# Will this change to a Trainium2 kernel pass its check?

The kernel runs 3 model parts in a row (sdxl, openelm, qwen317) on the 8 cores of one Trainium2 chip. It is written with Tile and Bass and kept as a source tree under src/, which a build step joins into one file. The check builds it, runs it in the instruction-level simulator with the race detector on, and compares the outputs with a reference. The source before the change passes.

## The change

~~~diff
--- a/src/schedule.py
+++ b/src/schedule.py
@@ -3,7 +3,7 @@
 from src.common.stream import Stream
 from src.openelm import attn as e_attn, ffn as e_ffn, hand_over, loads as e_loads, plan as e_plan, qkv as e_qkv, tables
 from src.qwen317 import ffn as q_ffn, intake as q_intake, loads as q_loads, plan as q_plan
-from src.sdxl import attn, cross_kv, ffn, loads as s_loads, plan as s_plan, qkv, rows
+from src.sdxl import attn, ffn, loads as s_loads, plan as s_plan, qkv, rows
 STEPS = ["setup", "s_self", "s_ckv", "s_mix", "s_oproj", "s_cq", "s_rows", "s_ag", "s_ffn", "s_rs", "e_in", "e_kv", "e_attn", "e_ag", "e_ffn", "e_rs",
          "q_in", "q_ag", "q_ffn", "q_rs", "q_sum", "end"]
 def plan(k):
@@ -25,7 +25,6 @@
         setup.load(k)
         attn.run(k)
         attn.exchange(k)
-        cross_kv.run(k)
         stream.go("wco", "gate", "up", hold=["opR", "ckR", "cvR"])
         rows.run(k)
         ffn.gather(k)
--- a/src/sdxl/attn.py
+++ b/src/sdxl/attn.py
@@ -38,7 +38,15 @@
         for kt in range(4):
             inst = s.pe.eng.transpose(pt[:, kt, 128 * j:128 * j + 128], t["P"][:, u % 4, 128 * kt:128 * kt + 128], t["ident"][:, :])
         self.turned[u] = s.pe.did(inst)
-        if j:
+        if hd == 4:
+            lane, cols = (s.act, s.dve)[j], slice(128 * j, 128 * j + 128)
+            n = lane.take(s.pe, self.turned[u], t["PT"][:, 0, :, cols], pt[:, :, cols])
+            s.ready(lane, n, s.k.pair[1])
+            if j:
+                self.put[hd] = lane, n
+            else:
+                s.pe.wait(lane, n)
+        elif j:
             lane = s.dve if hd % 2 else s.act
             if hd >= 2:
                 lane.wait(s.pe, self.mixed)
@@ -68,6 +76,7 @@
             if slots[-1] == 2:
                 lane = (s.dve, s.act)[(n + m) % 2]
                 used[lane.name] = lane, lane.take(s.pe, s.pe.did(inst), t[f"opS{m}"][:, a:a + width], ps[:, 0:width])
+                s.ready(*used[lane.name], s.k.pair[t.uses["attn"][f"out{m}"][n] // 2])
         for lane, n in used.values():
             s.ready(lane, n, t[f"opS{m}"])
 def run(k):
@@ -82,25 +91,27 @@
             heads.scores(u)
             if u < 4:
                 warm(s, 1 + u % 2, "attn")
-            source.go(0 if u < 4 else 2 if u == 6 else 4)
+            source.go((0, 0, 0, 0, 3, 3, 2, 3, 3, 2)[u])
             heads.normalize(u - 1)
             heads.turn(u - 2)
             if u == 6:
                 heads.mix(0)
         heads.normalize(9)
         put = source.take()
+        warm(s, 3, "attn")
         heads.turn(8)
         heads.mix(1)
         heads.turn(9)
-        s.pe.wait(s.act, max(put, heads.exp[9], heads.mixes[1]))
-        heads.project(0, (0, 1))
+        s.pe.wait(s.act, max(put, heads.exp[9]))
+        heads.project(0, (0,))
         heads.mix(2)
-        heads.project(1, (0, 1))
+        s.ready(s.act, heads.mixes[2], k.pair[2])
+        heads.project(0, (1,))
         heads.project(0, (2,))
-        heads.project(1, (2,))
+        heads.project(1, (0, 1, 2))
         s.finished(s.pe, "qT", "kTo", "kTr", "vo", "vr", "P", "PT", "ident", "mixS", "s_wo", "memT", "s_wckv")
-        s.finished(s.act, "P", "PT", "mixS", "st2", *k.pair)
-        s.finished(s.dve, "P", "PT", "st2", *k.pair)
+        s.finished(s.act, "P", "PT", "mixS", "st2")
+        s.finished(s.dve, "P", "PT", "st2")
 def exchange(k):
     t = k.t
     send_groups(k, [(sums_to_owners(t["opR"], [t["opS0"], t["opS1"]], 2), [t["opR"][:]]), cross_kv.sends(k)])
--- a/src/sdxl/cross_kv.py
+++ b/src/sdxl/cross_kv.py
@@ -1,17 +1,14 @@
 from src.common.arena import BF16
-from src.common.fold import add_row, halves
-from src.common.order import section
 from src.sdxl.config import CKV, KT_MEM
 RUN = 4
 def turn(s, half):
     t, n = s.k.t, KT_MEM // 2
-    ps = t.bank("ln1", "mem", half).bitcast(BF16).rearrange("p (k n) -> p k n", k=n)
+    ps = t.bank("qkv", "mem", half).bitcast(BF16).rearrange("p (k n) -> p k n", k=n)
     for i in range(n):
         g, j = divmod(n * half + i, RUN)
         first = 128 * RUN * g + j
         inst = s.pe.eng.transpose(ps[:, i, :], t["mem"][:, first:128 * RUN * (g + 1):RUN], t["ident"][:, :])
-    m = s.pe.did(inst)
-    return lambda: s.act.take(s.pe, m, t["memT"][:, n * half:n * half + n, :], ps)
+    s.act.take(s.pe, s.pe.did(inst), t["memT"][:, n * half:n * half + n, :], ps)
 class Products:
     def __init__(self, s):
         self.s, self.i = s, 0
@@ -27,17 +24,6 @@
         n = self.s.act.take(self.s.pe, self.made, self.s.k.t["ckvS"][:, :], self.ps)
         self.s.ready(self.s.act, n, self.s.k.t["ckvS"])
         return n
-def spread(s, i, pair):
-    n, lane = add_row(s, pair, s.k.t["rows6"][:, 2 + i, :], alone=True), (s.dve, s.act)[i % 2]
-    return lane, lane.take(s.pe, n, halves(s.k.t["norm4"][:, i, :]), pair[:, :, 0:320])
-def run(k):
-    t = k.t
-    with section(k, "spread_rows") as s:
-        for i in range(4):
-            spread(s, i, t.pair_of("cross_kv", "rows", i))
-        s.finished(s.pe, "rows6", "lanes2")
-        s.finished(s.act, "norm4", *k.pair)
-        s.finished(s.dve, "norm4", *k.pair)
 def sends(k):
     t = k.t
     return [(t[dst][:], t["ckvS"][:, CKV * i:CKV * i + CKV], "repeat", "R p f -> S p R f", {}) for i, dst in enumerate(("ckR", "cvR"))], [t["ckR"][:], t["cvR"][:]]
--- a/src/sdxl/ln1.py
+++ b/src/sdxl/ln1.py
@@ -2,7 +2,6 @@
 from src.common.consts import turn_vectors, vec
 from src.common.kernel import Act, Alu
 from src.common.warm import warm
-from src.sdxl import cross_kv
 from src.sdxl.config import EPS
 def stats(s, x, st, bn):
     dve = s.dve
@@ -40,13 +39,9 @@
     t, st, dve = s.k.t, s.k.t["st1"], s.dve
     s.act.eng.preload_act_table_set("natural_log_exp_and_others")
     copy = turn_vectors(s, 0, t.bank("ln1", "vectors"))
-    warm(s, 5, "ln1")
-    put_mem = cross_kv.turn(s, 0)
-    found = []
-    for j in range(2):
-        found.append(rstd(s, st[:, 4 * j:4 * j + 4], stats(s, t[f"x{j}"], st[:, 4 * j:4 * j + 4], st[:, 8 + 24 * j:32 + 24 * j].rearrange("p (a b) -> p a b", b=6))))
-        if j == 0:
-            put_mem()
+    warm(s, 10, "ln1")
+    found = [rstd(s, st[:, 4 * j:4 * j + 4], stats(s, t[f"x{j}"], st[:, 4 * j:4 * j + 4], st[:, 8 + 24 * j:32 + 24 * j].rearrange("p (a b) -> p a b", b=6)))
+             for j in range(2)]
     normed = []
     for j in range(2):
         dve.wait(s.act, found[j])
@@ -55,7 +50,5 @@
     copied = copy()
     dve.wait(dve, copied)
     s.act.wait(dve, copied)
-    ready = turn(s, normed)
-    cross_kv.turn(s, 1)()
-    return ready
+    return turn(s, normed)
 
--- a/src/sdxl/loads.py
+++ b/src/sdxl/loads.py
@@ -8,10 +8,10 @@
     out = {"x": []}
     for j in range(2):
         out["x"].append((t[f"x{j}"], t[f"x{j}"][:, :], x[bass.ds(half * 256 + 128 * j, 128), :]))
-    out["x"] += [(t["mem"], t["mem"][:, a:a + 1024], ins["sdxl_mem"][:, a:a + 1024]) for a in (0, 1024)]
     out["qkv"] = [(t["s_w" + n], t["s_w" + n][:].rearrange("p (g j) n -> p g j n", j=2), runs(ins["sdxl_w_" + n], 5, 2)) for n in "kvq"]
-    out["ckv"] = [(t["s_wckv"], t["s_wckv"][:, i].rearrange("p (g j) n -> p g j n", j=RUN), runs(ins[n], KT_MEM // RUN, RUN))
-                  for i, n in enumerate(("sdxl_w_ck", "sdxl_w_cv"))]
+    out["ckv"] = [(t["mem"], t["mem"][:], ins["sdxl_mem"][:, :])]
+    out["ckv"] += [(t["s_wckv"], t["s_wckv"][:, i].rearrange("p (g j) n -> p g j n", j=RUN), runs(ins[n], KT_MEM // RUN, RUN))
+                   for i, n in enumerate(("sdxl_w_ck", "sdxl_w_cv"))]
     wo, dst = ins["sdxl_w_o"], t["s_wo"]
     out["wo"] = [(dst, dst[:, 0:2, :], tiles(wo[0:256, :])), (dst, dst[0:64, 2, :], wo[256:320, :])]
     for n in ("cq", "co"):
--- a/src/sdxl/plan.py
+++ b/src/sdxl/plan.py
@@ -1,11 +1,11 @@
 from src.common.arena import F32, BF16
 BANKS = {
-    "ln1": [("turned", (0, 1, 2), ()), ("vectors", (7,), ()), ("spare", (6,), ()), ("mem", (5, 3), ())],
-    "qkv": [("spare", (6,), ()), ("k", (4, 5, 6), ("spare",)), ("v", (7, 0), ()), ("q", (1, 2, 3), ())],
+    "ln1": [("turned", (0, 1, 2), ()), ("vectors", (7,), ()), ("spare", (6,), ())],
+    "qkv": [("spare", (6,), ()), ("k", (4, 5, 6), ("spare",)), ("v", (7, 0), ()), ("q", (1, 2, 3), ()), ("mem", (4, 5), ("k",))],
     "attn": [("scores", (0, 1), ()), ("turned", (2, 3), ()), ("mixed", (4, 5, 4), ()), ("spare", (7,), ()), ("product", (6,), ()),
              ("out0", (0, 1, 7), ("scores", "spare")), ("out1", (3, 5, 6), ("turned", "mixed", "product"))],
-    "cross_kv": [("rows", tuple(range(8)), ())],
-    "rows": [("sums", (0, 1), ()), ("small", (2,), ()), ("turned", (3,), ()), ("vectors", (7,), ()), ("spare", (6,), ())],
+    "rows": [("sums", (0, 1), ()), ("spread", (2, 3, 4, 5, 6, 7, 2, 3), ()), ("vectors", (4,), ("spread",)), ("small", (2,), ("spread",)),
+             ("turned", (3,), ("spread",)), ("spare", (6,), ("spread",))],
     "cross": [("keys_turned", (7, 6), ()), ("queries", (4, 5), ()), ("queries_turned", (6,), ("keys_turned",)), ("scores", (0, 1, 2), ()),
               ("turned", (0, 1, 2), ("scores",)), ("spare", (3,), ()), ("mixed", (6, 7), ("queries_turned", "keys_turned")), ("next", (4, 5), ("queries",))],
     "ffn": [("spare", (7,), ()), ("ring", tuple(range(8)), ("spare",))],
@@ -28,7 +28,7 @@
     ("resid", 133376, [128, 640], F32, "s_oproj", "end"),
     ("rows6", 166912, [2, 6, 640], BF16, "setup", "s_rows"),
     ("row_down", 135936, [2, 640], BF16, "setup", "e_in"),
-    ("norm4", 161792, [128, 4, 640], BF16, "s_ckv", "s_rows"),
+    ("norm4", 161792, [128, 4, 640], BF16, "s_rows", "s_rows"),
     ("xg", 199680, [128, 640], F32, "s_rows", "s_rows"),
     ("opR", 37120, [64, 8, 640], BF16, "s_self", "s_oproj"),
     ("ckR", 141312, [128, 8, 160], BF16, "s_self", "s_rows"),
--- a/src/sdxl/qkv.py
+++ b/src/sdxl/qkv.py
@@ -2,7 +2,7 @@
 from src.common.matmul import accumulate
 from src.common.order import section
 from src.common.warm import warm
-from src.sdxl import ln1
+from src.sdxl import cross_kv, ln1
 from src.sdxl.config import HALF, HEADS, SCALE, SLOTS
 def run(k):
     t = k.t
@@ -11,7 +11,6 @@
         s.finished(pool, "kTo")
         pool.did(pool.eng.memset(t["kTo"][64:128, 2, :], 0.0))
         ready = ln1.run(s)
-        mem_put = act.n
         warm(s, 2, "qkv")
         hT = lambda kk: t["hT"][:, kk, :]
         def project(what, i, m, n, lhs, rhs, lane, out, scale=None):
@@ -22,15 +21,20 @@
             project("k", i, m, HALF, lambda kk: t["s_wk"][:, kk, cols], hT, (act, dve)[i % 2], t["kTo"][0:m, i, :])
         s.ready(act, act.n, t["kTo"])
         s.ready(dve, dve.n, t["kTo"])
+        keys = act.n, dve.n
         for j in range(2):
             project("v", j, 128, 64 * HEADS, lambda kk: t["hT"][:, kk, 128 * j:128 * j + 128], lambda kk: t["s_wv"][:, kk, :],
                     (dve, act)[j], t["vo"][:, j, :])
         s.ready(act, act.n, t["vo"])
         s.ready(dve, dve.n, t["vo"])
-        s.pe.wait(act, mem_put)
         for i, m in enumerate(SLOTS):
+            if i == 2:
+                s.pe.wait(act, keys[0])
+                s.pe.wait(dve, keys[1])
+                cross_kv.turn(s, 0)
             cols = slice(128 * i, 128 * i + m)
             project("q", i, m, HALF, lambda kk: t["s_wq"][:, kk, cols], hT, (dve, act)[i % 2], t["qT"][0:m, i, :], SCALE)
+        cross_kv.turn(s, 1)
         s.finished(s.pe, "s_wq", "s_wk", "s_wv", "hT", "xn0", "xn1", "ident", "vstage0", "mem")
         s.finished(act, "qT", "hT", "st1", "vecs0", "epsc", "memT", *k.pair)
         s.finished(dve, "qT", "hT", "st1", "vecs0", "x0", "x1", "xn0", "xn1", *k.pair)
--- a/src/sdxl/rows.py
+++ b/src/sdxl/rows.py
@@ -1,5 +1,5 @@
 from src.common.consts import turn_vectors
-from src.common.fold import halves, layer_norm, project, start_from, turn
+from src.common.fold import add_row, halves, layer_norm, project, start_from, turn
 from src.common.order import section
 from src.common.warm import warm
 from src.sdxl import cross
@@ -10,6 +10,18 @@
     t = s.k.t
     n = layer_norm(s, sums, n, t["norm4"][:, 2 * i, :], t["norm4"][:, 2 * i + 1, :], t["xg"], xn, t["stl"], t.bank("rows", "small"), "rows", EPS)
     return turn(s, xn, n, out, t.bank("rows", "turned")), keep(s, sums)
+def spread(s):
+    t, put = s.k.t, []
+    for i in range(4):
+        pair, lane = t.pair_of("rows", "spread", i), (s.dve, s.act)[i % 2]
+        if i == 3:
+            s.pe.wait(*put[0])
+        n = add_row(s, pair, t["rows6"][:, 2 + i, :], alone=True)
+        put.append((lane, lane.take(s.pe, n, halves(t["norm4"][:, i, :]), pair[:, :, 0:320])))
+    s.pe.wait(*put[1])
+    copied = turn_vectors(s, 1, t.bank("rows", "vectors"))()
+    s.pe.wait(*put[3])
+    return copied
 def add_partial(s, pair):
     t, counts = s.k.t, []
     for b in range(2):
@@ -23,10 +35,11 @@
 def run(k):
     t = k.t
     with section(k, "rows") as s:
-        copied = turn_vectors(s, 1, t.bank("rows", "vectors"))()
         sums = t.pair_of("rows", "sums")
+        start_from(s, sums, t["xr"], t["ident"], t["rows6"][:, 0, :])
+        copied = spread(s)
+        s.pe.wait(s.dve, copied)
         warm(s, 6, "rows")
-        start_from(s, sums, t["xr"], t["ident"], t["rows6"][:, 0, :])
         n = add_partial(s, sums)
         n, kept = norm(s, sums, n, 0, t["c_xn"], t["h2T"])
         cross.turn_keys(s, copied)
~~~

## Review

The change moves the calls of the memory transposes from ln1.py to qkv.py, drops the spread_rows section and rewrites the waits of attn. Which lines of the current src/sdxl/attn.py order the bank reuse among scores, turned, mixed and out?

~~~text
$ cat -n src/sdxl/attn.py | sed -n '1,80p'
1	from src.common.arena import BF16
2	from src.common.consts import make_pairs
3	from src.common.exchange import send_groups, sums_to_owners
4	from src.common.order import section
5	from src.common.softmax import divide, exponentials, minus_max
6	from src.common.warm import warm
7	from src.sdxl import cross_kv
8	from src.sdxl.config import SLOTS
9	class Heads:
10	    def __init__(self, s):
11	        self.s = s
12	        self.exp, self.norm, self.turned, self.put, self.mixes = {}, {}, {}, {}, {}
13	    def cols(self, u):
14	        st = self.s.k.t["st2"]
15	        return st[:, 3 * u:3 * u + 1], st[:, 3 * u + 1:3 * u + 2], st[:, 3 * u + 2:3 * u + 3]
16	    def scores(self, u):
17	        s, t = self.s, self.s.k.t
18	        hd, j = u // 2, u % 2
19	        i, rows = hd // 2, slice(64 * (hd % 2), 64 * (hd % 2) + 64)
20	        ps, (nmax, tot, _) = t.bank("attn", "scores", u % 2), self.cols(u)
21	        if u > 1:
22	            s.pe.wait(s.act, self.exp[u - 2])
23	        for half, keys in enumerate((t["kTo"], t["kTr"])):
24	            inst = s.pe.eng.matmul(ps[:, 256 * half:256 * half + 256], t["qT"][rows, i, 128 * j:128 * j + 128], keys[rows, i, :], start=True, stop=True)
25	        n = minus_max(s, s.pe.did(inst), ps, nmax)
26	        if u >= 4:
27	            s.act.wait(s.pe, self.turned[u - 4])
28	        self.exp[u] = exponentials(s, n, [ps], [t["P"][:, u % 4, :]], nmax, tot)
29	    def normalize(self, u):
30	        _, tot, inv = self.cols(u)
31	        self.norm[u] = divide(self.s, self.exp[u], [self.s.k.t["P"][:, u % 4, :]], tot, inv)
32	    def turn(self, u):
33	        s, t, hd, j = self.s, self.s.k.t, u // 2, u % 2
34	        pt = t.bank("attn", "turned", hd % 2).bitcast(BF16).rearrange("p (k n) -> p k n", k=4)
35	        s.pe.wait(s.dve, self.norm[u])
36	        if hd >= 2:
37	            s.pe.wait(*self.put[hd - 2])
38	        for kt in range(4):
39	            inst = s.pe.eng.transpose(pt[:, kt, 128 * j:128 * j + 128], t["P"][:, u % 4, 128 * kt:128 * kt + 128], t["ident"][:, :])
40	        self.turned[u] = s.pe.did(inst)
41	        if j:
42	            lane = s.dve if hd % 2 else s.act
43	            if hd >= 2:
44	                lane.wait(s.pe, self.mixed)
45	            self.put[hd] = lane, lane.take(s.pe, self.turned[u], t["PT"][:, hd % 2], pt)
46	    def mix(self, i):
47	        s, t, m = self.s, self.s.k.t, SLOTS[i]
48	        heads = range(2 * i, 2 * i + m // 64)
49	        for hd in heads:
50	            s.pe.wait(*self.put[hd])
51	        mp = t.bank("attn", "mixed", i)[:, 0:256]
52	        for kt in range(4):
53	            v = (t["vo"], t["vr"])[kt // 2][:, kt % 2, :]
54	            for hd in heads:
55	                p = 64 * (hd % 2)
56	                inst = s.pe.eng.matmul(mp[p:p + 64, :], v[:, 64 * hd:64 * hd + 64], t["PT"][:, hd % 2, kt, :], start=kt == 0, stop=kt == 3)
57	        self.mixed = s.pe.did(inst)
58	        order = lambda ap, axes: ap.rearrange(f"p ({axes}) -> p r m t", r=8, m=2)
59	        self.mixes[i] = s.act.take(s.pe, self.mixed, order(t["mixS"][0:m, i, :], "m r t"), order(mp[0:m, :], "r m t"))
60	    def project(self, m, slots):
61	        s, t, used = self.s, self.s.k.t, {}
62	        for n, ps in enumerate(t.banks("attn", f"out{m}")):
63	            a, width = 512 * n, min(512, 1280 - 512 * n)
64	            for i in slots:
65	                s.pe.wait(s.act, self.mixes[i])
66	                rows = SLOTS[i]
67	                inst = s.pe.eng.matmul(ps[:, 0:width], t["mixS"][0:rows, i, 128 * m:128 * m + 128], t["s_wo"][0:rows, i, a:a + width], start=i == 0, stop=i == 2)
68	            if slots[-1] == 2:
69	                lane = (s.dve, s.act)[(n + m) % 2]
70	                used[lane.name] = lane, lane.take(s.pe, s.pe.did(inst), t[f"opS{m}"][:, a:a + width], ps[:, 0:width])
71	        for lane, n in used.values():
72	            s.ready(lane, n, t[f"opS{m}"])
73	def run(k):
74	    with section(k, "attn") as s:
75	        make_pairs(s)
76	        heads, source = Heads(s), cross_kv.Products(s)
77	        heads.scores(0)
78	        heads.scores(1)
79	        warm(s, 8, "attn")
80	        heads.normalize(0)
~~~

The same file continues past line 80 with the run function that the change edits. Which order do the current exp, mix, turn and project steps follow on the tensor engine?

~~~text
$ cat -n src/sdxl/attn.py | sed -n '80,130p'
80	        heads.normalize(0)
81	        for u in range(2, 10):
82	            heads.scores(u)
83	            if u < 4:
84	                warm(s, 1 + u % 2, "attn")
85	            source.go(0 if u < 4 else 2 if u == 6 else 4)
86	            heads.normalize(u - 1)
87	            heads.turn(u - 2)
88	            if u == 6:
89	                heads.mix(0)
90	        heads.normalize(9)
91	        put = source.take()
92	        heads.turn(8)
93	        heads.mix(1)
94	        heads.turn(9)
95	        s.pe.wait(s.act, max(put, heads.exp[9], heads.mixes[1]))
96	        heads.project(0, (0, 1))
97	        heads.mix(2)
98	        heads.project(1, (0, 1))
99	        heads.project(0, (2,))
100	        heads.project(1, (2,))
101	        s.finished(s.pe, "qT", "kTo", "kTr", "vo", "vr", "P", "PT", "ident", "mixS", "s_wo", "memT", "s_wckv")
102	        s.finished(s.act, "P", "PT", "mixS", "st2", *k.pair)
103	        s.finished(s.dve, "P", "PT", "st2", *k.pair)
104	def exchange(k):
105	    t = k.t
106	    send_groups(k, [(sums_to_owners(t["opR"], [t["opS0"], t["opS1"]], 2), [t["opR"][:]]), cross_kv.sends(k)])
~~~

Lines 33 to 57 show PT indexed by head modulo 2, and mix reading PT for heads 2*i upward; lines 92 to 94 put turn(8) ahead of mix(1). Hazards named: the new copy of head 4 into PT index 0 ahead of mix(1), the memory load order, the bank orders of qkv and rows. How does order.py define ready, finished and wait?

~~~text
$ cat -n src/common/order.py | sed -n '1,80p'
1	from contextlib import contextmanager
2	from concourse import mybir
3	class Lane:
4	    def __init__(self, name, eng, sem):
5	        self.name, self.eng, self.sem = name, eng, sem
6	        self.start()
7	    def start(self):
8	        self.n, self.seen = 0, {}
9	    def did(self, inst):
10	        inst.then_inc(self.sem, 1)
11	        self.n += 1
12	        return self.n
13	    def wait(self, lane, n=None):
14	        n = lane.n if n is None else n
15	        if self.seen.get(lane.name, 0) < n:
16	            self.eng.wait_ge(lane.sem, n)
17	            self.seen[lane.name] = n
18	    def copy(self, out, src, scale=None):
19	        if self.name == "act":
20	            return self.did(self.eng.copy(out, src) if scale is None else self.eng.activation(out, src, mybir.ActivationFunctionType.Copy, scale=scale))
21	        if scale is None:
22	            return self.did(self.eng.tensor_copy(out, src))
23	        return self.did(self.eng.tensor_scalar(out=out, in0=src, scalar1=scale, scalar2=None, op0=mybir.AluOpType.mult))
24	    def take(self, pe, n, out, src, scale=None):
25	        self.wait(pe, n)
26	        return self.copy(out, src, scale)
27	class Section:
28	    def __init__(self, k, done):
29	        self.k, self.done, self.last = k, done, []
30	        self.pe, self.act, self.dve, self.pool = (k.lanes[n] for n in ("pe", "act", "dve", "pool"))
31	        for lane in k.lanes.values():
32	            lane.start()
33	    def ready(self, lane, n, *tensors):
34	        self.done.setdefault((lane.sem, n), []).extend(t[:] for t in tensors)
35	    def finished(self, lane, *tensors):
36	        self.last.append((lane, [self.k.t[t] if isinstance(t, str) else t for t in tensors]))
37	    def close(self):
38	        for lane, tensors in self.last:
39	            self.ready(lane, lane.n, *tensors)
40	@contextmanager
41	def section(k, name):
42	    done = {}
43	    with k.tc.tile_critical(name=name, done=done):
44	        s = Section(k, done)
45	        yield s
46	        s.close()
~~~

The attn lines did show the order of scores, turns, mixes and projections on the tensor engine; the placement of PT and the lives of the tiles were not shown. At which offsets and for which steps do PT, mem, memT, norm4 and the other sdxl tiles live?

~~~text
$ cat -n src/sdxl/plan.py | sed -n '1,75p'
1	from src.common.arena import F32, BF16
2	BANKS = {
3	    "ln1": [("turned", (0, 1, 2), ()), ("vectors", (7,), ()), ("spare", (6,), ()), ("mem", (5, 3), ())],
4	    "qkv": [("spare", (6,), ()), ("k", (4, 5, 6), ("spare",)), ("v", (7, 0), ()), ("q", (1, 2, 3), ())],
5	    "attn": [("scores", (0, 1), ()), ("turned", (2, 3), ()), ("mixed", (4, 5, 4), ()), ("spare", (7,), ()), ("product", (6,), ()),
6	             ("out0", (0, 1, 7), ("scores", "spare")), ("out1", (3, 5, 6), ("turned", "mixed", "product"))],
7	    "cross_kv": [("rows", tuple(range(8)), ())],
8	    "rows": [("sums", (0, 1), ()), ("small", (2,), ()), ("turned", (3,), ()), ("vectors", (7,), ()), ("spare", (6,), ())],
9	    "cross": [("keys_turned", (7, 6), ()), ("queries", (4, 5), ()), ("queries_turned", (6,), ("keys_turned",)), ("scores", (0, 1, 2), ()),
10	              ("turned", (0, 1, 2), ("scores",)), ("spare", (3,), ()), ("mixed", (6, 7), ("queries_turned", "keys_turned")), ("next", (4, 5), ("queries",))],
11	    "ffn": [("spare", (7,), ()), ("ring", tuple(range(8)), ("spare",))],
12	    "sum": [("sums", (6, 7), ()), ("spare", (4,), ())],
13	}
14	REGIONS = [
15	    ("s_wq", 0, [128, 10, 320], BF16, "setup", "s_self"),
16	    ("s_wk", 6400, [128, 10, 320], BF16, "setup", "s_self"),
17	    ("s_wv", 12800, [128, 10, 320], BF16, "setup", "s_self"),
18	    ("s_wckv", 19200, [128, 2, 16, 160], BF16, "setup", "s_self"),
19	    ("s_wo", 29440, [128, 3, 1280], BF16, "setup", "s_self"),
20	    *((f"opS{m}", 47360 + 2560 * m, [128, 1280], BF16, "s_self", "s_mix") for m in range(2)),
21	    ("s_wcq", 60160, [128, 10, 1280], BF16, "setup", "s_cq"),
22	    ("s_wco", 85760, [128, 10, 1280], BF16, "setup", "s_rows"),
23	    ("s_wg", 0, [128, 10, 640], BF16, "s_mix", "s_ffn"),
24	    ("s_wu", 12800, [128, 10, 640], BF16, "s_mix", "s_ffn"),
25	    ("s_wdn", 111360, [128, 5, 1280], BF16, "s_mix", "s_ffn"),
26	    ("permS", 130304, [128, 128], BF16, "setup", "e_in"),
27	    ("stl", 132352, [128, 20], F32, "s_rows", "s_rows"),
28	    ("resid", 133376, [128, 640], F32, "s_oproj", "end"),
29	    ("rows6", 166912, [2, 6, 640], BF16, "setup", "s_rows"),
30	    ("row_down", 135936, [2, 640], BF16, "setup", "e_in"),
31	    ("norm4", 161792, [128, 4, 640], BF16, "s_ckv", "s_rows"),
32	    ("xg", 199680, [128, 640], F32, "s_rows", "s_rows"),
33	    ("opR", 37120, [64, 8, 640], BF16, "s_self", "s_oproj"),
34	    ("ckR", 141312, [128, 8, 160], BF16, "s_self", "s_rows"),
35	    ("cvR", 143872, [128, 8, 160], BF16, "s_self", "s_rows"),
36	    ("h3Ra", 146432, [128, 8, 320], BF16, "s_ag", "s_ffn"),
37	    ("h3Rb", 151552, [128, 8, 320], BF16, "s_ag", "s_ffn"),
38	    ("rsR", 156672, [128, 8, 640], BF16, "s_rs", "e_in"),
39	    ("y0R", 166912, [128, 8, 640], BF16, "s_ffn", "end"),
40	    *((f"x{j}", 156672 + 2560 * j, [128, 1280], BF16, "setup", "s_self") for j in range(2)),
41	    *((f"xn{j}", 161792 + 2560 * j, [128, 1280], BF16, "s_self", "s_self") for j in range(2)),
42	    ("st1", 132608, [128, 64], F32, "s_self", "s_self"),
43	    ("st2", 132864, [128, 30], F32, "s_self", "s_self"),
44	    ("hT", 177152, [128, 10, 256], BF16, "s_self", "s_self"),
45	    ("qT", 187392, [128, 3, 256], BF16, "s_self", "s_self"),
46	    ("kTo", 188928, [128, 3, 256], BF16, "s_self", "s_self"),
47	    ("kTr", 190464, [128, 3, 256], BF16, "s_self", "s_self"),
48	    ("vo", 192000, [128, 2, 320], BF16, "s_self", "s_self"),
49	    ("vr", 193280, [128, 2, 320], BF16, "s_self", "s_self"),
50	    ("P", 194560, [128, 4, 512], BF16, "s_self", "s_self"),
51	    ("PT", 198656, [128, 2, 4, 256], BF16, "s_self", "s_self"),
52	    ("mixS", 202752, [128, 3, 256], BF16, "s_self", "s_self"),
53	    ("xr", 204800, [128, 640], BF16, "setup", "s_oproj"),
54	    ("mem", 111360, [128, 2048], BF16, "setup", "s_self"),
55	    ("memT", 115456, [128, 16, 128], BF16, "s_self", "s_self"),
56	    ("ckvS", 146432, [128, 320], BF16, "s_self", "s_mix"),
57	    ("ckT", 179712, [128, 10, 128], BF16, "s_rows", "s_rows"),
58	    ("c_xn", 182272, [128, 640], BF16, "s_rows", "s_rows"),
59	    ("h2T", 183552, [128, 10, 64], BF16, "s_rows", "s_rows"),
60	    ("cq", 184832, [128, 640], BF16, "s_rows", "s_rows"),
61	    ("cqT", 186112, [128, 10, 64], BF16, "s_rows", "s_rows"),
62	    ("cmT", 187392, [128, 10, 64], BF16, "s_rows", "s_rows"),
63	    ("cP", 194560, [128, 10, 128], BF16, "s_rows", "s_rows"),
64	    ("cPT", 197120, [128, 10, 128], BF16, "s_rows", "s_rows"),
65	    ("stc", 132864, [128, 32], F32, "s_rows", "s_rows"),
66	    ("f_xn", 177152, [128, 640], BF16, "s_rows", "s_rows"),
67	    ("h3S", 178432, [128, 10, 64], BF16, "s_rows", "s_ag"),
68	    ("hid", 187392, [128, 5, 512], BF16, "s_ffn", "s_ffn"),
69	    ("gel", 192512, [128, 2, 512], BF16, "s_ffn", "s_ffn"),
70	    *((f"rsS{m}", 194560 + 2560 * m, [128, 1280], BF16, "s_ffn", "s_rs") for m in range(4)),
71	    ("y0", 204800, [128, 640], BF16, "e_in", "end"),
72	]
~~~

plan.py line 51 gives PT shape [128, 2, 4, 256], so heads 2 and 4 share index 0. The attn lines left open when the mem transfer is issued under the new loads list, since it moves from the x group to the ckv group. In which order does schedule.py start the load groups relative to the sections?

~~~text
$ cat -n src/schedule.py | sed -n '1,75p'
1	from src.common import consts, setup
2	from src.common.order import section
3	from src.common.stream import Stream
4	from src.openelm import attn as e_attn, ffn as e_ffn, hand_over, loads as e_loads, plan as e_plan, qkv as e_qkv, tables
5	from src.qwen317 import ffn as q_ffn, intake as q_intake, loads as q_loads, plan as q_plan
6	from src.sdxl import attn, cross_kv, ffn, loads as s_loads, plan as s_plan, qkv, rows
7	STEPS = ["setup", "s_self", "s_ckv", "s_mix", "s_oproj", "s_cq", "s_rows", "s_ag", "s_ffn", "s_rs", "e_in", "e_kv", "e_attn", "e_ag", "e_ffn", "e_rs",
8	         "q_in", "q_ag", "q_ffn", "q_rs", "q_sum", "end"]
9	def plan(k):
10	    for table in (consts.REGIONS, s_plan.REGIONS, e_plan.REGIONS, q_plan.REGIONS):
11	        k.t.place_all(table)
12	    for table in (s_plan.BANKS, e_plan.BANKS, q_plan.BANKS):
13	        k.t.plan_banks(table)
14	    return Stream(k, s_loads.loads(k) | e_loads.loads(k) | q_loads.loads(k))
15	def run(k):
16	    stream = plan(k)
17	    with k.tc.manual_schedule():
18	        stream.go("x", "qkv")
19	        stream.go("ckv", "wo", "wcq")
20	        setup.load_first(k)
21	        with section(k, "constants") as s:
22	            consts.make(s)
23	        qkv.run(k)
24	        qkv.exchange(k)
25	        setup.load(k)
26	        attn.run(k)
27	        attn.exchange(k)
28	        cross_kv.run(k)
29	        stream.go("wco", "gate", "up", hold=["opR", "ckR", "cvR"])
30	        rows.run(k)
31	        ffn.gather(k)
32	        setup.burst(k, "small_tables", k.pool, tables.small_loads(k))
33	        stream.go("down", "e_qkv", "e_wo", hold=["h3Ra", "h3Rb"])
34	        ffn.run(k)
35	        ffn.exchange(k)
36	        hand_over.finish(k)
37	        stream.go("e_up", hold=["rsR"])
38	        with e_qkv.exchange(k):
39	            hand_over.run(k)
40	        stream.go("q_gate0", "q_gate1", hold=["kvR"])
41	        e_attn.run(k)
42	        e_ffn.gather(k)
43	        stream.go("e_down", "q_up0", "q_up1", hold=["e_hRa", "e_hRb"])
44	        with e_ffn.exchange(k):
45	            e_ffn.run(k)
46	        stream.go("q_down0", hold=["e_rsR"])
47	        q_intake.run(k)
48	        q_ffn.gather(k)
49	        q_intake.own_out(k)
50	        q_intake.send_out(k)
51	        stream.go("q_down1", hold=["q_hR"])
52	        hand_over.store_out(k)
53	        q_intake.store_out(k)
54	        q_ffn.run(k)
55	        q_ffn.exchange(k)
56	        q_ffn.finish(k)
~~~

Lines 18 to 19 of schedule.py and line 54 of plan.py show mem from setup on and the ckv group started ahead of the sections. plan.py named the banks of qkv, but not the waits between them. Which lanes read k, v and q banks in the present qkv.py, and in which order?

~~~text
$ cat -n src/sdxl/qkv.py | sed -n '1,60p'
1	from src.common.exchange import to_sibling
2	from src.common.matmul import accumulate
3	from src.common.order import section
4	from src.common.warm import warm
5	from src.sdxl import ln1
6	from src.sdxl.config import HALF, HEADS, SCALE, SLOTS
7	def run(k):
8	    t = k.t
9	    with section(k, "qkv") as s:
10	        act, dve, pool = s.act, s.dve, s.pool
11	        s.finished(pool, "kTo")
12	        pool.did(pool.eng.memset(t["kTo"][64:128, 2, :], 0.0))
13	        ready = ln1.run(s)
14	        mem_put = act.n
15	        warm(s, 2, "qkv")
16	        hT = lambda kk: t["hT"][:, kk, :]
17	        def project(what, i, m, n, lhs, rhs, lane, out, scale=None):
18	            ps = t.bank("qkv", what, i)[0:m, 0:n]
19	            lane.take(s.pe, accumulate(s, ps, lhs, rhs, ready, ready=ready), out, ps, scale)
20	        for i, m in enumerate(SLOTS):
21	            cols = slice(128 * i, 128 * i + m)
22	            project("k", i, m, HALF, lambda kk: t["s_wk"][:, kk, cols], hT, (act, dve)[i % 2], t["kTo"][0:m, i, :])
23	        s.ready(act, act.n, t["kTo"])
24	        s.ready(dve, dve.n, t["kTo"])
25	        for j in range(2):
26	            project("v", j, 128, 64 * HEADS, lambda kk: t["hT"][:, kk, 128 * j:128 * j + 128], lambda kk: t["s_wv"][:, kk, :],
27	                    (dve, act)[j], t["vo"][:, j, :])
28	        s.ready(act, act.n, t["vo"])
29	        s.ready(dve, dve.n, t["vo"])
30	        s.pe.wait(act, mem_put)
31	        for i, m in enumerate(SLOTS):
32	            cols = slice(128 * i, 128 * i + m)
33	            project("q", i, m, HALF, lambda kk: t["s_wq"][:, kk, cols], hT, (dve, act)[i % 2], t["qT"][0:m, i, :], SCALE)
34	        s.finished(s.pe, "s_wq", "s_wk", "s_wv", "hT", "xn0", "xn1", "ident", "vstage0", "mem")
35	        s.finished(act, "qT", "hT", "st1", "vecs0", "epsc", "memT", *k.pair)
36	        s.finished(dve, "qT", "hT", "st1", "vecs0", "x0", "x1", "xn0", "xn1", *k.pair)
37	def exchange(k):
38	    t = k.t
39	    to_sibling(k, "siblings", [(t["kTr"], t["kTo"]), (t["vr"], t["vo"])])
~~~

attn.py line 76 builds cross_kv.Products and lines 85 and 91 drive it, line 85 with counts that the change alters; its body was not shown in full. How many steps does Products take in total, and which lane copies its bank?

~~~text
$ cat -n src/sdxl/cross_kv.py | sed -n '1,50p'
1	from src.common.arena import BF16
2	from src.common.fold import add_row, halves
3	from src.common.order import section
4	from src.sdxl.config import CKV, KT_MEM
5	RUN = 4
6	def turn(s, half):
7	    t, n = s.k.t, KT_MEM // 2
8	    ps = t.bank("ln1", "mem", half).bitcast(BF16).rearrange("p (k n) -> p k n", k=n)
9	    for i in range(n):
10	        g, j = divmod(n * half + i, RUN)
11	        first = 128 * RUN * g + j
12	        inst = s.pe.eng.transpose(ps[:, i, :], t["mem"][:, first:128 * RUN * (g + 1):RUN], t["ident"][:, :])
13	    m = s.pe.did(inst)
14	    return lambda: s.act.take(s.pe, m, t["memT"][:, n * half:n * half + n, :], ps)
15	class Products:
16	    def __init__(self, s):
17	        self.s, self.i = s, 0
18	        self.ps = s.k.t.bank("attn", "product")[:, 0:2 * CKV]
19	    def go(self, n):
20	        s, t = self.s, self.s.k.t
21	        for kk in range(self.i, min(self.i + n, KT_MEM)):
22	            inst = s.pe.eng.matmul(self.ps.rearrange("p (a n) -> p a n", a=2), t["memT"][:, kk, :], t["s_wckv"][:, :, kk, :], start=kk == 0, stop=kk == KT_MEM - 1)
23	            if kk == KT_MEM - 1:
24	                self.made = s.pe.did(inst)
25	        self.i += n
26	    def take(self):
27	        n = self.s.act.take(self.s.pe, self.made, self.s.k.t["ckvS"][:, :], self.ps)
28	        self.s.ready(self.s.act, n, self.s.k.t["ckvS"])
29	        return n
30	def spread(s, i, pair):
31	    n, lane = add_row(s, pair, s.k.t["rows6"][:, 2 + i, :], alone=True), (s.dve, s.act)[i % 2]
32	    return lane, lane.take(s.pe, n, halves(s.k.t["norm4"][:, i, :]), pair[:, :, 0:320])
33	def run(k):
34	    t = k.t
35	    with section(k, "spread_rows") as s:
36	        for i in range(4):
37	            spread(s, i, t.pair_of("cross_kv", "rows", i))
38	        s.finished(s.pe, "rows6", "lanes2")
39	        s.finished(s.act, "norm4", *k.pair)
40	        s.finished(s.dve, "norm4", *k.pair)
41	def sends(k):
42	    t = k.t
43	    return [(t[dst][:], t["ckvS"][:, CKV * i:CKV * i + CKV], "repeat", "R p f -> S p R f", {}) for i, dst in enumerate(("ckR", "cvR"))], [t["ckR"][:], t["cvR"][:]]
~~~

qkv.py shows which lanes read k banks. What does rows.py read from norm4, rows6 and the banks?

~~~text
$ cat -n src/sdxl/rows.py | sed -n '1,60p'
1	from src.common.consts import turn_vectors
2	from src.common.fold import halves, layer_norm, project, start_from, turn
3	from src.common.order import section
4	from src.common.warm import warm
5	from src.sdxl import cross
6	from src.sdxl.config import EPS, KT
7	def keep(s, pair):
8	    return s.dve.did(s.dve.eng.tensor_copy(halves(s.k.t["resid"][:]), pair[:, :, 0:320]))
9	def norm(s, sums, n, i, xn, out):
10	    t = s.k.t
11	    n = layer_norm(s, sums, n, t["norm4"][:, 2 * i, :], t["norm4"][:, 2 * i + 1, :], t["xg"], xn, t["stl"], t.bank("rows", "small"), "rows", EPS)
12	    return turn(s, xn, n, out, t.bank("rows", "turned")), keep(s, sums)
13	def add_partial(s, pair):
14	    t, counts = s.k.t, []
15	    for b in range(2):
16	        for g in range(4):
17	            for h in range(2):
18	                for c in range(2):
19	                    lanes = slice(64 * c + 32 * h, 64 * c + 32 * h + 32)
20	                    inst = s.pe.eng.matmul(pair[lanes, b, 0:320], t["permS"][0:64, 64 * c:64 * c + 32], t["opR"][:, 2 * g + h, 320 * b:320 * b + 320], start=False, stop=g == 3)
21	        counts.append(s.pe.did(inst))
22	    return counts
23	def run(k):
24	    t = k.t
25	    with section(k, "rows") as s:
26	        copied = turn_vectors(s, 1, t.bank("rows", "vectors"))()
27	        sums = t.pair_of("rows", "sums")
28	        warm(s, 6, "rows")
29	        start_from(s, sums, t["xr"], t["ident"], t["rows6"][:, 0, :])
30	        n = add_partial(s, sums)
31	        n, kept = norm(s, sums, n, 0, t["c_xn"], t["h2T"])
32	        cross.turn_keys(s, copied)
33	        q = cross.queries(s, n)
34	        sums = t.pair_of("cross", "next")
35	        cross.attend(s, q, kept)
36	        n = project(s, sums, lambda i: t["cmT"][:, i, :], lambda i: t["s_wco"][:, i, :], range(KT), first=False)
37	        n, kept = norm(s, sums, [n, n], 1, t["f_xn"], t["h3S"])
38	        s.ready(s.dve, n, t["h3S"])
39	        s.finished(s.pe, "opR", "permS", "xr", "rows6", "lanes2", "resid", "identf", "ident", "pair2", "h2T", "s_wco", "ckR", "cq", "cqT", "ckT",
40	                   "cvR", "cP", "cPT", "cmT", "c_xn", "f_xn", "stl", "vstage1", *k.pair)
41	        s.finished(s.act, "cq", "stl", "epsc", "stc", "cP", "cPT", "cmT", "ckT")
42	        s.finished(s.dve, "resid", "norm4", "xg", "vecs1", "h2T", "cq", "cqT", "ckT", "stc", "stl", "cP", "cPT", "cmT",
43	                   "c_xn", "f_xn", *k.pair)
~~~

cross_kv.py lines 31 and 32 use add_row and halves; their body and the lanes that read norm4 in layer_norm were not shown. Does layer_norm order its norm4 reads after the act copies of rows 1 and 3?

~~~text
$ cat -n src/common/fold.py | sed -n '1,70p'
1	from src.common.arena import BF16
2	from src.common.kernel import Act, Alu
3	from src.common.warm import warm
4	def halves(ap):
5	    return ap.rearrange("p (a n) -> p a n", a=2)
6	def start_from(s, pair, resid, ident, bias):
7	    for b in range(2):
8	        s.pe.eng.matmul(pair[:, b, 0:320], ident[:, :], resid[:, 320 * b:320 * b + 320], start=True, stop=False)
9	    add_row(s, pair, bias)
10	def add_row(s, pair, row, alone=False):
11	    for b in range(2):
12	        inst = s.pe.eng.matmul(pair[:, b, 0:320], s.k.t["lanes2"][:, :], row[:, 320 * b:320 * b + 320], start=alone, stop=alone)
13	    return s.pe.did(inst)
14	def project(s, pair, lhs, w, steps, first=True):
15	    pe = s.pe
16	    for i in steps:
17	        for b in range(2):
18	            for c in range(2):
19	                col = 640 * c + 320 * b
20	                inst = pe.eng.matmul(pair[64 * c:64 * c + 64, b, 0:320], lhs(i), w(i)[:, col:col + 320],
21	                                     start=first and i == steps[0], stop=i == steps[-1])
22	    return pe.did(inst)
23	def layer_norm(s, pair, n, gain, bias, xg, xn, st, small, stage, eps):
24	    k, pe, act, dve = s.k, s.pe, s.act, s.dve
25	    bn, mom, tot = st[:, 0:12].rearrange("p (a b) -> p a b", b=6), st[:, 12:14], st[:, 14:18]
26	    warm(s, 5, stage)
27	    for b in range(2):
28	        dve.wait(pe, n[b])
29	        m = dve.did(dve.eng.bn_stats(out=bn[:, b, :], in_=pair[:, b, 0:320]))
30	    dve.wait(dve, m)
31	    dve.wait(dve, dve.did(dve.eng.bn_aggr(out=mom, in_=bn)))
32	    m = dve.did(dve.eng.scalar_tensor_tensor(out=mom[:, 1:2], in0=mom[:, 0:1], scalar=mom[:, 0:1], in1=mom[:, 1:2], op0=Alu.mult, op1=Alu.add))
33	    pe.wait(dve, m)
34	    m = pe.did(pe.eng.matmul(small[:, 0:2], k.t["pair2"][:, :], mom, start=True, stop=True))
35	    warm(s, 6, stage)
36	    dve.wait(pe, m)
37	    dve.wait(dve, dve.did(dve.eng.tensor_copy(tot[:, 0:2], small[:, 0:2])))
38	    m = dve.did(dve.eng.scalar_tensor_tensor(out=tot[:, 2:3], in0=tot[:, 0:1], scalar=tot[:, 0:1], in1=tot[:, 1:2], op0=Alu.mult, op1=Alu.subtract))
39	    act.wait(dve, m)
40	    r = tot[:, 3:4]
41	    act.wait(act, act.did(act.eng.activation(r, tot[:, 2:3], Act.Ln, scale=-1.0, bias=k.eps[eps])))
42	    a = act.did(act.eng.activation(r, r, Act.Exp, scale=-0.5))
43	    dve.wait(dve, dve.did(dve.eng.scalar_tensor_tensor(out=halves(xg[:]), in0=pair[:, :, 0:320], scalar=tot[:, 0:1], in1=halves(gain), op0=Alu.subtract, op1=Alu.mult)))
44	    dve.wait(act, a)
45	    return dve.did(dve.eng.scalar_tensor_tensor(out=xn[:], in0=xg[:], scalar=r, in1=bias, op0=Alu.mult, op1=Alu.add))
46	def turn(s, xn, n, out, bank):
47	    k, pe, dve = s.k, s.pe, s.dve
48	    ps = bank.bitcast(BF16)[:, 0:640].rearrange("p (j n) -> p j n", j=5)
49	    pe.wait(dve, n)
50	    for j in range(5):
51	        inst = pe.eng.transpose(ps[:, j, :], xn[:, 128 * j:128 * j + 128], k.t["ident"][:, :])
52	    dve.wait(pe, pe.did(inst))
53	    return dve.did(dve.eng.tensor_copy(out[:].rearrange("p (c j) n -> p j c n", c=2), ps.rearrange("p j (c n) -> p j c n", c=2)))
~~~

The fold.py lines answered that layer_norm reads norm4 on dve behind PE counts. attn.py line 8 takes SLOTS from src/sdxl/config.py, and cross_kv.py line 4 takes KT_MEM from it. Which SLOTS values decide which heads mix(1) takes and which PT index each one reads, and what is KT_MEM?

~~~text
$ cat -n src/sdxl/config.py | sed -n '1,12p'
1	EPS = 1e-5
2	KT, KT_MEM = 10, 16
3	HEADS, HALF = 5, 256
4	SLOTS = (128, 128, 64)
5	OWN = 64
6	SCALE = 0.125
7	CKV = 160
8	HIDDEN = 5
~~~

config.py line 4 gives SLOTS (128, 128, 64), so mix(1) takes heads 2 and 3 and reads PT index 0 for head 2. Lines 21 to 29 of cross_kv.py show a clamp at KT_MEM, 16, and the new counts 3, 3, 2, 3, 3, 2 add to 16, so the last product step is reached and the act copy is fed. An altered PT half matters only if the softmax of heads differ. Does reference.py show the inputs and the attention that set those probabilities?

~~~text
$ cat -n reference.py | sed -n '1,70p'
1	"""3 layers in a row; each one after the first takes a block of the output before it, and every output is returned.
2	1. One SDXL transformer block layer on 512 positions, attending to 128 source positions.
3	2. One OpenELM-450M layer on a 256-token prompt.
4	3. The MLP half of one Qwen3-1.7B layer on 128 tokens.
5	"""
6	import jax
7	import jax.numpy as jnp
8	kernel_name = 'stack_sdxl_openelm_qwen317'
9	
10	def _draw(key, shape, scale, shift):
11	    return (shift + scale * jax.random.normal(key, shape, jnp.float32)).astype(jnp.bfloat16)
12	
13	def _angles(first, count, width, base):
14	    steps = base ** (-jnp.arange(0, width, 2, dtype=jnp.float32) / width)
15	    return jnp.arange(first, first + count, dtype=jnp.float32)[:, None] * steps[None, :]
16	
17	def setup_inputs():
18	    ks = jax.random.split(jax.random.key(0), 44)
19	    return {'sdxl_x': _draw(ks[0], (512, 1280), 1.0, 0.0), 'sdxl_mem': _draw(ks[1], (128, 2048), 1.0, 0.0), 'sdxl_g_a': _draw(ks[2], (1280,), 0.1, 1.0), 'sdxl_b_a': _draw(ks[3], (1280,), 0.1, 0.0), 'sdxl_w_q': _draw(ks[4], (1280, 1280), 0.036336, 0.0), 'sdxl_w_k': _draw(ks[5], (1280, 1280), 0.036336, 0.0), 'sdxl_w_v': _draw(ks[6], (1280, 1280), 0.027951, 0.0), 'sdxl_w_o': _draw(ks[7], (1280, 1280), 0.055902, 0.0), 'sdxl_b_o': _draw(ks[8], (1280,), 0.1, 0.0), 'sdxl_g_c': _draw(ks[9], (1280,), 0.1, 1.0), 'sdxl_b_c': _draw(ks[10], (1280,), 0.1, 0.0), 'sdxl_w_cq': _draw(ks[11], (1280, 1280), 0.036336, 0.0), 'sdxl_w_ck': _draw(ks[12], (2048, 1280), 0.028726, 0.0), 'sdxl_w_cv': _draw(ks[13], (2048, 1280), 0.022097, 0.0), 'sdxl_w_co': _draw(ks[14], (1280, 1280), 0.055902, 0.0), 'sdxl_b_co': _draw(ks[15], (1280,), 0.1, 0.0), 'sdxl_g_m': _draw(ks[16], (1280,), 0.1, 1.0), 'sdxl_b_m': _draw(ks[1
20	
21	def _ln(v, gain, bias, eps):
22	    c = v - jnp.mean(v, axis=-1, keepdims=True)
23	    return c * jax.lax.rsqrt(jnp.mean(c * c, axis=-1, keepdims=True) + eps) * gain + bias
24	
25	def _rms(v, gain, eps):
26	    return v * jax.lax.rsqrt(jnp.mean(v * v, axis=-1, keepdims=True) + eps) * gain
27	
28	def _turn_openelm(v, cos, sin):
29	    n = cos.shape[-1]
30	    lo, hi, rest = (v[..., :n].copy(), v[..., n:2 * n].copy(), v[..., 2 * n:].copy())
31	    return jnp.concatenate([lo * cos - hi * sin, hi * cos + lo * sin, rest], axis=-1)
32	
33	def _sdxl(x, mem, g_a, b_a, w_q, w_k, w_v, w_o, b_o, g_c, b_c, w_cq, w_ck, w_cv, w_co, b_co, g_m, b_m, w_gate, b_gate, w_up, b_up, w_down, b_down):
34	    x, mem, g_a, b_a, w_q, w_k, w_v, w_o, b_o, g_c, b_c, w_cq, w_ck, w_cv, w_co, b_co, g_m, b_m, w_gate, b_gate, w_up, b_up, w_down, b_down = (a.astype(jnp.float32) for a in (x, mem, g_a, b_a, w_q, w_k, w_v, w_o, b_o, g_c, b_c, w_cq, w_ck, w_cv, w_co, b_co, g_m, b_m, w_gate, b_gate, w_up, b_up, w_down, b_down))
35	    h = _ln(x, g_a, b_a, 1e-05)
36	    q = (h @ w_q).reshape(512, 20, 1, 64)
37	    k = (h @ w_k).reshape(512, 20, 64)
38	    val = (h @ w_v).reshape(512, 20, 64)
39	    s = jnp.einsum('tkge,rke->kgtr', q, k) * 0.125
40	    mix = jnp.einsum('kgtr,rke->tkge', jax.nn.softmax(s, axis=-1), val).reshape(512, 1280)
41	    y = mix @ w_o + b_o
42	    x = x + y
43	    h = _ln(x, g_c, b_c, 1e-05)
44	    q = (h @ w_cq).reshape(512, 20, 1, 64)
45	    k = (mem @ w_ck).reshape(128, 20, 64)
46	    val = (mem @ w_cv).reshape(128, 20, 64)
47	    s = jnp.einsum('tkge,rke->kgtr', q, k) * 0.125
48	    mix = jnp.einsum('kgtr,rke->tkge', jax.nn.softmax(s, axis=-1), val).reshape(512, 1280)
49	    y = mix @ w_co + b_co
50	    x = x + y
51	    h = _ln(x, g_m, b_m, 1e-05)
52	    hid = jax.nn.gelu(h @ w_gate + b_gate, approximate=True) * (h @ w_up + b_up)
53	    y = hid @ w_down + b_down
54	    x = x + y
55	    return x.astype(jnp.bfloat16)
56	
57	def _openelm(x, g_a, w_q, w_k, w_v, g_qn, g_kn, w_o, g_m, w_gate, w_up, w_down, cos, sin):
58	    x, g_a, w_q, w_k, w_v, g_qn, g_kn, w_o, g_m, w_gate, w_up, w_down, cos, sin = (a.astype(jnp.float32) for a in (x, g_a, w_q, w_k, w_v, g_qn, g_kn, w_o, g_m, w_gate, w_up, w_down, cos, sin))
59	    h = _rms(x, g_a, 1e-06)
60	    q = (h @ w_q).reshape(256, 3, 4, 64)
61	    k = (h @ w_k).reshape(256, 3, 64)
62	    val = (h @ w_v).reshape(256, 3, 64)
63	    q = _rms(q, g_qn, 1e-06)
64	    k = _rms(k, g_kn, 1e-06)
65	    q = _turn_openelm(q, cos[:, None, None, :], sin[:, None, None, :])
66	    k = _turn_openelm(k, cos[:, None, :], sin[:, None, :])
67	    s = jnp.einsum('tkge,rke->kgtr', q, k) * 0.125
68	    gap = jnp.arange(256)[:, None] - jnp.arange(256)[None, :]
69	    s = jnp.where(gap >= 0, s, -jnp.inf)
70	    mix = jnp.einsum('kgtr,rke->tkge', jax.nn.softmax(s, axis=-1), val).reshape(256, 768)
~~~

reference.py lines 35 to 41 apply softmax per head with q and k weights of scale 0.036336, so heads have distinct probabilities; the tolerance was not shown. PT index 0 is rewritten ahead of mix(1). Does the check report that as wrong values?

## Verdict

1. The change copies head 4 in two halves, moves the calls of the memory transposes from ln1.py to qkv.py, folds spread_rows into rows and releases PSUM pairs early.
2. PT has two head slots (plan.py 51), so heads 2 and 4 share index 0. Before, attn.py 41 to 45 copied head 4 in turn(9), after waiting self.mixed of mix(1).
3. Now turn(8) lets act copy head 4 into columns 0 to 127 of PT index 0, and PE waits for that copy. mix(1) follows in run, takes heads 2 and 3 (lines 47 and 48) and reads PT index 0 for head 2 (line 56). The order is complete, so no race arises; head 2's v meets head 4's probabilities for half of the queries.
4. qkv: PE waits both key counts before banks 4 and 5; mem loads ahead of the section (schedule.py 18 and 19). Closed.
5. Products: 3+3+2+3+3+2 is 16, KT_MEM. Closed.
6. Rows: PE waits put[0], put[1], the copied count and put[3] before reusing banks; dve reads norm4 behind PE counts (fold.py 28). Closed.
7. The tolerance was not seen; softmax differs by head (reference.py 35 to 41), so the error likely exceeds it.

Forecast: wrong values.

## The check

~~~text
tile_stack_sdxl_openelm_qwen317.py: 41 modules, 1606 lines
Relative error of output 0 in the simulator: 1.590e-01
Relative error of output 1 in the simulator: 1.764e-01
Relative error of output 2 in the simulator: 1.981e-01
E   AssertionError: relative error 1.589844e-01 > 2e-2 in output 0
E   assert 0.15898436281395426 < 0.02
1 failed
~~~

## Finding the cause

The check answered with relative error 1.589844e-01 against 2e-2 in output 0, and the same order of error in outputs 1 and 2; wrong values. In which lines of the changed attn.py do turn(8) and mix(1) stand?

~~~text
$ cat -n src/sdxl/attn.py | sed -n '32,111p'
32	    def turn(self, u):
33	        s, t, hd, j = self.s, self.s.k.t, u // 2, u % 2
34	        pt = t.bank("attn", "turned", hd % 2).bitcast(BF16).rearrange("p (k n) -> p k n", k=4)
35	        s.pe.wait(s.dve, self.norm[u])
36	        if hd >= 2:
37	            s.pe.wait(*self.put[hd - 2])
38	        for kt in range(4):
39	            inst = s.pe.eng.transpose(pt[:, kt, 128 * j:128 * j + 128], t["P"][:, u % 4, 128 * kt:128 * kt + 128], t["ident"][:, :])
40	        self.turned[u] = s.pe.did(inst)
41	        if hd == 4:
42	            lane, cols = (s.act, s.dve)[j], slice(128 * j, 128 * j + 128)
43	            n = lane.take(s.pe, self.turned[u], t["PT"][:, 0, :, cols], pt[:, :, cols])
44	            s.ready(lane, n, s.k.pair[1])
45	            if j:
46	                self.put[hd] = lane, n
47	            else:
48	                s.pe.wait(lane, n)
49	        elif j:
50	            lane = s.dve if hd % 2 else s.act
51	            if hd >= 2:
52	                lane.wait(s.pe, self.mixed)
53	            self.put[hd] = lane, lane.take(s.pe, self.turned[u], t["PT"][:, hd % 2], pt)
54	    def mix(self, i):
55	        s, t, m = self.s, self.s.k.t, SLOTS[i]
56	        heads = range(2 * i, 2 * i + m // 64)
57	        for hd in heads:
58	            s.pe.wait(*self.put[hd])
59	        mp = t.bank("attn", "mixed", i)[:, 0:256]
60	        for kt in range(4):
61	            v = (t["vo"], t["vr"])[kt // 2][:, kt % 2, :]
62	            for hd in heads:
63	                p = 64 * (hd % 2)
64	                inst = s.pe.eng.matmul(mp[p:p + 64, :], v[:, 64 * hd:64 * hd + 64], t["PT"][:, hd % 2, kt, :], start=kt == 0, stop=kt == 3)
65	        self.mixed = s.pe.did(inst)
66	        order = lambda ap, axes: ap.rearrange(f"p ({axes}) -> p r m t", r=8, m=2)
67	        self.mixes[i] = s.act.take(s.pe, self.mixed, order(t["mixS"][0:m, i, :], "m r t"), order(mp[0:m, :], "r m t"))
68	    def project(self, m, slots):
69	        s, t, used = self.s, self.s.k.t, {}
70	        for n, ps in enumerate(t.banks("attn", f"out{m}")):
71	            a, width = 512 * n, min(512, 1280 - 512 * n)
72	            for i in slots:
73	                s.pe.wait(s.act, self.mixes[i])
74	                rows = SLOTS[i]
75	                inst = s.pe.eng.matmul(ps[:, 0:width], t["mixS"][0:rows, i, 128 * m:128 * m + 128], t["s_wo"][0:rows, i, a:a + width], start=i == 0, stop=i == 2)
76	            if slots[-1] == 2:
77	                lane = (s.dve, s.act)[(n + m) % 2]
78	                used[lane.name] = lane, lane.take(s.pe, s.pe.did(inst), t[f"opS{m}"][:, a:a + width], ps[:, 0:width])
79	                s.ready(*used[lane.name], s.k.pair[t.uses["attn"][f"out{m}"][n] // 2])
80	        for lane, n in used.values():
81	            s.ready(lane, n, t[f"opS{m}"])
82	def run(k):
83	    with section(k, "attn") as s:
84	        make_pairs(s)
85	        heads, source = Heads(s), cross_kv.Products(s)
86	        heads.scores(0)
87	        heads.scores(1)
88	        warm(s, 8, "attn")
89	        heads.normalize(0)
90	        for u in range(2, 10):
91	            heads.scores(u)
92	            if u < 4:
93	                warm(s, 1 + u % 2, "attn")
94	            source.go((0, 0, 0, 0, 3, 3, 2, 3, 3, 2)[u])
95	            heads.normalize(u - 1)
96	            heads.turn(u - 2)
97	            if u == 6:
98	                heads.mix(0)
99	        heads.normalize(9)
100	        put = source.take()
101	        warm(s, 3, "attn")
102	        heads.turn(8)
103	        heads.mix(1)
104	        heads.turn(9)
105	        s.pe.wait(s.act, max(put, heads.exp[9]))
106	        heads.project(0, (0,))
107	        heads.mix(2)
108	        s.ready(s.act, heads.mixes[2], k.pair[2])
109	        heads.project(0, (1,))
110	        heads.project(0, (2,))
111	        heads.project(1, (0, 1, 2))
~~~

Lines 102 to 104 of the changed attn.py answered the question: turn(8) stands ahead of mix(1), line 43 writes PT index 0 at once, and line 64 reads that index for head 2. Does placing mix(1) ahead of turn(8) bring the outputs within the tolerance of 2e-2?

The message names a relative error of 1.589844e-01 in output 0. The set-off is the new hd == 4 branch of Heads.turn, lines 41 to 48 of src/sdxl/attn.py: turn(8) makes act copy head 4's first 128 columns into PT index 0, and line 48 holds PE until that copy is done. run calls turn(8) at line 102 and mix(1) at line 103, so mix(1), which takes heads 2 and 3, reads PT index 0 at line 64 after its first 128 columns went over to head 4. Head 2's values are then mixed with head 4's probabilities for those queries. The older branch, lines 49 to 53, copied at j == 1 and, if hd >= 2, after a wait on self.mixed.

~~~diff
--- a/src/sdxl/attn.py
+++ b/src/sdxl/attn.py
@@ -99,8 +99,8 @@
         heads.normalize(9)
         put = source.take()
         warm(s, 3, "attn")
+        heads.mix(1)
         heads.turn(8)
-        heads.mix(1)
         heads.turn(9)
         s.pe.wait(s.act, max(put, heads.exp[9]))
         heads.project(0, (0,))
~~~

The check likely passes. mix(1) reads head 2 from PT index 0 first; the act copy of turn(8) waits for turned[8], which PE counts after mix(1), so the overwrite follows the read. The split copy, the early pair releases and the folded spread stay as the change set them.

~~~text
tile_stack_sdxl_openelm_qwen317.py: 41 modules, 1606 lines
Relative error of output 0 in the simulator: 4.892e-03
Relative error of output 1 in the simulator: 6.229e-03
Relative error of output 2 in the simulator: 7.330e-03
1 passed
~~~

The fix was run again with one part left out at a time (lines of the changed kernel):
- src/sdxl/attn.py:102: needed; without it: E   KeyError: 1
- src/sdxl/attn.py:103: needed; without it: E   AssertionError: relative error 1.589844e-01 > 2e-2 in output 0

## Why

In src/sdxl/attn.py, PT is indexed by head modulo 2, so heads 2 and 4 share index 0. In the changed kernel, turn(8) lets act copy head 4's first 128 columns into that index and holds PE until the copy is done. mix(1), called next, then reads index 0 for head 2, so head 2's values meet head 4's probabilities for those queries. The check reported a relative error of 1.589844e-01 in output 0. Swapping the two calls alone brought it to 4.892e-03, and the check passed. With the later mix(1) call left in place (line 103), 1.589844e-01 came back.

In these runs, copying part of head 4 into PT index 0 before the last mix(1) had read head 2 there gave wrong values, while copying head 4 after that read held.

Read before the verdict: src/sdxl/attn.py:1-80, src/sdxl/attn.py:80-130, src/common/order.py:1-80, src/sdxl/plan.py:1-75, src/schedule.py:1-75, src/sdxl/qkv.py:1-60, src/sdxl/cross_kv.py:1-50, src/sdxl/rows.py:1-60, src/common/fold.py:1-70, src/sdxl/config.py:1-12, reference.py:1-70.
